# Will this change to a Trainium2 kernel pass its check?

The kernel runs 3 model parts in a row (persimmon, moonl, qwen317) on the 8 cores of one Trainium2 chip. It is written with Tile and Bass and kept as a source tree under src/, which a build step joins into one file. The check builds it, runs it in the instruction-level simulator with the race detector on, and compares the outputs with a reference. The source before the change passes.

## The change

~~~diff
--- a/src/common/job.py
+++ b/src/common/job.py
@@ -13,7 +13,7 @@
         self.early, self.late = tc.alloc_semaphore("section_open"), tc.alloc_semaphore("section_result")
         self.stream = Stream(self, depth=12)
         self.exchange = Exchange(self)
-        self.rank, self.rank_on_act = self.sp.partition_id(), self.act.partition_id()
+        self.rank = self.sp.partition_id()
         self.done, self.results, self.sends = None, [], 0
     @contextmanager
     def section(self):
--- a/src/persimmon/norm_in.py
+++ b/src/persimmon/norm_in.py
@@ -1,47 +1,52 @@
 from concourse import mybir
 from src.common.flip import flip_rows
 from src.common.norms import layer_stats, part_stats
-from src.common.order import hold
+from src.common.order import Ring, Slot, hold
 from src.persimmon.config import BLOCKS, EPS
 Op, Act = mybir.AluOpType, mybir.ActivationFunctionType
-ROWS = 48
-ON_ACT = (2, 5, 8, 11, 14)
-def columns(job):
+ON_ACT = (2, 3, 4, 5)
+def columns(job, landed):
     m = job.mem
     job.touch(m.norm_cols16, m.norm_cols)
-    hold(job.dve, *job.norm_cols_marks)
+    hold(job.dve, landed)
     job.norm_cols_ready = job.V.tick(job.dve.tensor_copy(m.norm_cols[:], m.norm_cols16[:]))
-def norm_half(job, half, arrived):
-    m, dve = job.mem, job.dve
-    x, out = getattr(m, f"rows{half}"), getattr(m, f"normed{half}")
-    job.touch(x, out, m.room)
-    hold(dve, *arrived)
-    parts = [(i, x[:, 512 * i : 512 * i + 512]) for i in range(4)]
-    last = part_stats(job, parts, m.room[:ROWS, :])
-    mean, scale, ready = layer_stats(job, last, EPS, m.room[:ROWS, :])
-    hold(dve, ready)
-    return job.V.tick(dve.tensor_scalar(out[:], x[:], mean, scale, Op.subtract, Op.mult))
-def flip_half(job, half, normed, banks):
-    m = job.mem
-    src, out = getattr(m, f"normed{half}"), getattr(m, f"firstT{half}")
-    job.touch(src, m.norm_cols)
-    hold(job.dve, job.norm_cols_ready)
-    hold(job.act, job.norm_cols_ready)
-    block = lambda k: src[:].rearrange("p (c k) -> p k c", k=BLOCKS)[:, k, :]
-    gain, bias = (lambda k: m.norm_cols[:, 0, k : k + 1]), (lambda k: m.norm_cols[:, 1, k : k + 1])
-    marks, _ = flip_rows(job, block, ROWS, BLOCKS, banks, out, gain, bias, (normed, job.tables_ready))
-    job.result([out], marks)
-def arrange(job, half):
-    m, marks = job.mem, []
-    src = getattr(m, f"first{half}")
-    job.touch(m.hT)
-    for k in range(BLOCKS):
-        dst = m.hT[:, k, 384 * half : 384 * half + 384].rearrange("p (t r i) -> p r t i", t=3, r=8)
-        part = src[:, :, k, :].rearrange("p r (t i) -> p r t i", i=16)
-        if k in ON_ACT:
-            marks.append(job.A.tick(job.act.activation(dst, part, Act.Copy)))
+class Entry:
+    def __init__(self, job):
+        m = job.mem
+        self.job, self.rooms, self.rows = job, Ring([Slot(m.room), Slot(m.room2)]), Ring([Slot(m.normed0), Slot(m.normed1)])
+        self.tile, self.flipped = {}, {}
+    def stats(self, t):
+        job, room, x = self.job, self.rooms.next(), getattr(self.job.mem, f"input{t}")
+        job.touch(room.t, x)
+        hold(job.dve, job.x_marks[t], room.free)
+        self.tile[t] = x, room, part_stats(job, [(i, x[:, 512 * i : 512 * i + 512]) for i in range(4)], room.t[:])
+    def root(self, t):
+        x, room, last = self.tile[t]
+        self.tile[t] = x, room, layer_stats(self.job, last, EPS, room.t[:])
+    def norm(self, t):
+        job, act, dve = self.job, self.job.act, self.job.dve
+        (x, room, (mean, scale, ready)), rows = self.tile[t], self.rows.next()
+        job.touch(rows.t)
+        if t in ON_ACT:
+            shift = room.t[:, 28:29]
+            hold(dve, ready)
+            shifted = job.V.tick(dve.tensor_scalar(shift, mean, scale, -1.0, Op.mult, Op.mult))
+            hold(act, shifted, rows.free)
+            room.free = job.A.tick(act.activation(rows.t[:], x[:], Act.Identity, bias=shift, scale=scale))
         else:
-            marks.append(job.V.tick(job.dve.tensor_copy(dst, part)))
-    job.result([src], [marks[-1], marks[-2]])
-    return marks
+            hold(dve, ready, rows.free)
+            room.free = job.V.tick(dve.tensor_scalar(rows.t[:], x[:], mean, scale, Op.subtract, Op.mult))
+        self.tile[t] = rows, room.free
+    def flip(self, t, banks):
+        job, m, (rows, normed) = self.job, self.job.mem, self.tile[t]
+        job.touch(m.norm_cols, m.hT, rows.t)
+        if t == 0:
+            hold(job.dve, job.norm_cols_ready)
+            hold(job.act, job.norm_cols_ready)
+        blocks = rows.t[:].rearrange("p (c k) -> p k c", k=BLOCKS)
+        out = m.hT[:, :, 128 * t : 128 * t + 128]
+        gain, bias = (lambda k: m.norm_cols[:, 0, k : k + 1]), (lambda k: m.norm_cols[:, 1, k : k + 1])
+        marks, rows.free = flip_rows(job, lambda k: blocks[:, k, :], 128, BLOCKS, banks, out, gain, bias, (normed, job.tables_ready))
+        self.flipped[t] = [marks[0]] * (BLOCKS // 2) + [marks[1]] * (BLOCKS // 2)
+        return rows.free
 
--- a/src/persimmon/opening.py
+++ b/src/persimmon/opening.py
@@ -7,47 +7,36 @@
 class Opening:
     def __init__(self, job):
         m = self.mem = job.mem
-        self.job = job
-        job.touch(m.rows0, m.rows1)
-        batches = [Batch(job, engine, f"own_rows{half}") for half, engine in enumerate((job.sp, job.act))]
-        for j in range(3):
-            for half, batch in enumerate(batches):
-                plan.load_own_rows(job, half, j, batch)
-        self.own = [[b.landed()] for b in batches]
-        plan.load_norm_columns(job)
-        job.wqkv_marks = [[], []]
+        self.job, job.x_marks, job.wqkv_marks = job, [], [[], []]
+        plan.load_tile(job, 0)
         plan.load_projections(job, 0)
+        plan.load_tile(job, 1)
         plan.load_projections(job, 1)
+        for t in range(2, 6):
+            plan.load_tile(job, t)
         tables.load(job)
-        self.rows, self.angles = Batch(job, job.act, "rows_landed"), Batch(job, job.act, "angles_landed")
+        columns, self.rows, self.angles = (Batch(job, job.act, f"{n}_landed") for n in ("columns", "rows", "angles"))
+        plan.load_norm_columns(job, columns)
         plan.load_rows(job, self.rows, self.angles)
+        plan.load_own_rows(job)
+        plan.load_weights(job)
         job.act.preload_act_table_set("natural_log_exp_and_others")
         norms.constants(job)
+        tables.cast(job)
+        norm_in.columns(job, columns.landed())
         job.v_marks, job.qkT_marks = [None] * 6, [None] * 6
         clear(job)
-        self.rotation, self.sets, self.full, self.flipped = Rotation(job), {}, {}, {}
-    def norm(self, half):
-        job, m = self.job, self.mem
-        normed = norm_in.norm_half(job, half, self.own[half])
-        if not half:
-            tables.cast(job)
-            norm_in.columns(job)
-        norm_in.flip_half(job, half, normed, m.banks[4:6] if half else m.banks[6:8])
+        self.entry, self.rotation, self.sets, self.full = norm_in.Entry(job), Rotation(job), {}, {}
     def spread(self, vectors):
         tables.vectors(self.job, vectors)
         spread_rows(self.job, self.rows.landed(), self.angles.landed(), self.mem.banks[6:8])
         turn_tables(self.job)
-    def arrange(self, half):
-        marks = norm_in.arrange(self.job, half)
-        if half:
-            plan.load_weights(self.job, marks[-2:])
-        self.flipped.update(dict.fromkeys(range(3 * half, 3 * half + 3), marks))
     def banks(self, t):
         return (self.mem.banks[t], self.mem.banks[3 + t]) if t < 3 else (self.mem.banks[1], self.mem.banks[3])
-    def all(self, t):
-        self.full[t] = project(self.job, t, self.flipped[t], *self.banks(t))
+    def part(self, t, blocks):
+        self.full[t] = project(self.job, t, self.entry.flipped[t], *self.banks(t), blocks)
     def quarter(self, t, i):
-        self.full[t] = project(self.job, t, self.flipped[t], *self.banks(t), range(4 * i, 4 * i + 4))
+        self.part(t, range(4 * i, 4 * i + 4))
     def begin(self, t):
         self.sets[t] = self.rotation.begin(t, self.full[t], *self.banks(t))
     def measure(self, t):
@@ -56,22 +45,42 @@
         self.rotation.finish(self.sets[t])
     def flip(self, t, bank):
         self.rotation.flip(t, self.sets[t], self.mem.banks[bank])
+    def enter(self, t):
+        return self.entry.flip(t, self.mem.banks[6:8])
+    def ready(self, t):
+        self.entry.root(t)
+        self.entry.norm(t)
+        if t < 5:
+            self.entry.stats(t + 1)
+    def around(self, t):
+        self.part(t, range(0, 8))
+        self.enter(t + 1)
+        self.part(t, range(8, 16))
     def projections(self, vectors):
-        self.arrange(0)
-        self.all(0)
+        self.entry.stats(0)
+        self.ready(0)
+        self.enter(0)
+        self.ready(1)
+        self.around(0)
         self.spread(vectors)
+        self.ready(2)
         self.begin(0)
-        self.all(1)
-        self.arrange(1)
+        self.around(1)
+        self.ready(3)
         self.measure(0)
         self.begin(1)
         self.finish(0)
-        self.all(2)
+        self.around(2)
+        self.ready(4)
         self.measure(1)
         self.begin(2)
         self.finish(1)
         self.flip(0, 7)
         tables.columns(self.job, self.mem.banks[6])
+        self.enter(4)
+        self.ready(5)
+    def last_tile(self):
+        plan.load_down(self.job, [self.enter(5)])
     def close(self):
         plan.load_bias_rows(self.job, [self.sets[5].summed, self.sets[5].ready])
         plan.load_base(self.job, [self.full[5]])
--- a/src/persimmon/plan.py
+++ b/src/persimmon/plan.py
@@ -10,8 +10,8 @@
 VECTORS = [f"persimmon_{n}" for n in ("g_m", "b_m", "b_up")]
 def place(mem):
     put = mem.place
-    put("first0", (128, 8, 16, 48), BF16, 0, (0, 0))
-    put("first1", (128, 8, 16, 48), BF16, 12288, (0, 0))
+    for t in range(6):
+        put(f"input{t}", (128, 2048), BF16, 4096 * t, (0, 0))
     put("gathered0", (128, 8, 16, 32), BF16, 24576, (1, 4))
     put("gathered1", (128, 8, 16, 16), BF16, 32768, (1, 4))
     put("gathered2", (128, 8, 16, 48), BF16, 36864, (1, 4))
@@ -21,7 +21,7 @@
     put("wqkv", (128, 3, 16, 256), BF16, 49152, (0, 0))
     put("wup", (128, 16, 1024), BF16, 73728, (0, 4))
     put("wdn0", (128, 2, 2048), BF16, 106496, (3, 6))
-    put("wdn1", (128, 6, 2048), BF16, 114688, (0, 6))
+    put("wdn1", (128, 6, 2048), BF16, 114688, (0.5, 6))
     put("qz", (128, 4, 768), BF16, 106496, (0, 2))
     put("wo", (128, 2, 2048), BF16, 139264, (0, 2))
     put("kT", (128, 2, 768), BF16, 147456, (1, 2))
@@ -42,8 +42,8 @@
     put("norm_cols16", (128, 2, 16), BF16, 179968, (0, 0))
     put("norm_cols", (128, 2, 16), F32, 180032, (0, 0))
     put("qkv_bias", (128, 768), BF16, 195072, (0.5, 0.5))
-    put("normed0", (48, 2048), BF16, 147456, (0, 0))
-    put("normed1", (48, 2048), BF16, 173056, (0, 0))
+    put("normed0", (128, 2048), BF16, 131072, (0, 0))
+    put("normed1", (128, 2048), BF16, 135168, (0, 0))
     put("table32", (128, 608), F32, 181248, (0, 0))
     put("vec_rows", (128, 128), BF16, 186048, (0, 0))
     put("base0", (49, 2048), BF16, 49152, (1, 2))
@@ -54,8 +54,6 @@
     attend.place(mem, "p_", 173056, (1, 2))
     for i in range(3):
         put(f"send{i}", (128, 2048), BF16, 181248 + 4096 * i, (1, 10))
-    put("firstT0", (128, 16, 48), BF16, 193536, (0, 0))
-    put("firstT1", (128, 16, 48), BF16, 195072, (0, 0))
     put("flipped0", (128, 16, 32), BF16, 193536, (1, 4))
     put("flipped1", (128, 16, 16), BF16, 194560, (1, 4))
     put("flipped2", (128, 16, 48), BF16, 195072, (1, 4))
@@ -70,11 +68,15 @@
     put("room", (128, 32), F32, 210528, (0, 11))
     put("room2", (128, 32), F32, 210656, (0, 11))
     put("eps", (128, 2), F32, 210784, (0, 11))
-def load_norm_columns(job):
+def load_tile(job, t):
+    x = getattr(job.mem, f"input{t}")
+    job.touch(x)
+    job.x_marks.append(job.stream.load(x[:], job.ins["persimmon_x"][128 * t : 128 * t + 128, :]))
+def load_norm_columns(job, batch):
     m, ins = job.mem, job.ins
     job.touch(m.norm_cols16)
-    cols = ((j, ins[f"persimmon_{n}"].rearrange("(p k) -> p k", k=16)) for j, n in enumerate(("g_a", "b_a")))
-    job.norm_cols_marks = [job.stream.load(m.norm_cols16[:, j, :], src) for j, src in cols]
+    for j, n in enumerate(("g_a", "b_a")):
+        batch.load(m.norm_cols16[:, j, :], ins[f"persimmon_{n}"].rearrange("(p k) -> p k", k=16))
 def load_projections(job, part):
     m, ks = job.mem, slice(8 * part, 8 * part + 8)
     job.touch(m.wqkv)
@@ -90,23 +92,31 @@
         at += src.shape[1]
     for j, n in enumerate(("cos", "sin")):
         angles.load(m.angles[:, j], ins[f"persimmon_{n}"].rearrange("(t p) c -> p t c", p=128))
-def load_weights(job, after):
+def load_weights(job):
     m, ins, load = job.mem, job.ins, job.stream.load
-    job.touch(m.wo, m.wup, m.wdn1)
+    job.touch(m.wo, m.wup)
     wo = ins["persimmon_w_o"].rearrange("(k p) c -> p k c", p=128)
-    job.wo_marks = [load(m.wo[:, k, :], wo[:, k, :], after) for k in range(2)]
+    job.wo_marks = [load(m.wo[:, k, :], wo[:, k, :]) for k in range(2)]
     wup = ins["persimmon_w_up"].rearrange("(k p) c -> p k c", p=128)
     job.wup_marks = [load(m.wup[:, 4 * k : 4 * k + 4, :], wup[:, 4 * k : 4 * k + 4, :]) for k in range(4)]
-    wdn = ins["persimmon_w_down"].rearrange("(k p) c -> p k c", p=128)
-    job.wdn_marks = [load(m.wdn1[:, 2 * k - 2 : 2 * k, :], wdn[:, 2 * k : 2 * k + 2, :]) for k in range(1, 4)]
+def load_down(job, after):
+    m = job.mem
+    job.touch(m.wdn1)
+    wdn = job.ins["persimmon_w_down"].rearrange("(k p) c -> p k c", p=128)
+    parts = ((m.wdn1[:, 2 * k - 2 : 2 * k, :], wdn[:, 2 * k : 2 * k + 2, :]) for k in range(1, 4))
+    job.wdn_marks = [job.stream.load(dst, src, after) for dst, src in parts]
 def load_down_rest(job, after):
     job.touch(job.mem.wdn0)
     wdn = job.ins["persimmon_w_down"].rearrange("(k p) c -> p k c", p=128)
     job.wdn_marks.append(job.stream.load(job.mem.wdn0[:], wdn[:, :2, :], after))
-def load_own_rows(job, half, j, batch):
-    rows, first = getattr(job.mem, f"rows{half}"), job.rank if batch.engine is job.sp else job.rank_on_act
-    row = first * 16 + 128 * (3 * half + j)
-    batch.load(rows[16 * j : 16 * j + 16, :], job.ins["persimmon_x"][bass.ds(row, 16), :])
+def load_own_rows(job):
+    m = job.mem
+    job.touch(m.rows0, m.rows1)
+    job.own_marks = [[], []]
+    for t in range(6):
+        rows, j = getattr(m, f"rows{t // 3}"), t % 3
+        src = job.ins["persimmon_x"][bass.ds(job.rank * 16 + 128 * t, 16), :]
+        job.own_marks[t // 3].append(job.stream.load(rows[16 * j : 16 * j + 16, :], src))
 def load_base(job, after):
     m, ins = job.mem, job.ins
     job.touch(m.base0)
--- a/src/persimmon/program.py
+++ b/src/persimmon/program.py
@@ -3,27 +3,22 @@
 from src.persimmon import attention, middle, mlp
 from src.persimmon.opening import Opening
 def opening(job, vectors):
-    m, x, waiting = job.mem, job.exchange, []
+    waiting = []
     def step():
         done = next(steps)
         if done:
             job.result([done[1]], done[2])
             waiting.append(done[:2])
-    with x.block([m.first0[:], m.first1[:]], sends=2):
-        with job.section():
-            first = Opening(job)
-            first.norm(0)
-        x.gather(m.first0[:], m.firstT0[:])
-        with job.section():
-            first.norm(1)
-        x.gather(m.first1[:], m.firstT1[:])
     with job.section():
+        first = Opening(job)
         first.projections(vectors)
         steps = attention.begin(job).tiles(range(6), job.send_rows)
         advance(steps, 2)
         for t in (3, 4, 5):
             for i in range(4):
                 first.quarter(t, i)
+                if (t, i) == (3, 0):
+                    first.last_tile()
                 step()
                 if i == 0:
                     first.flip(t - 2, 7)
@@ -40,9 +35,9 @@
         step()
         first.flip(5, 7)
         first.close()
-    return first.own, steps, waiting
-def attention_and_up(job, own, steps, waiting, begun, raised):
-    m, x = job.mem, job.exchange
+    return steps, waiting
+def attention_and_up(job, steps, waiting, begun, raised):
+    m, x, own = job.mem, job.exchange, job.own_marks
     received = m.numbered("recv", range(6))
     def sums(group, n, bank):
         return middle.sum_rows(job, group, own[0], Ring([m.banks[bank]]), range(n, n + 1), True)
~~~

## Review

Which byte ranges and phases does each tile of plan.py take, and who shares bytes with input0 to input5, normed0, normed1 and wdn1?

~~~text
$ cat -n src/persimmon/plan.py | sed -n '1,78p'
1	import concourse.bass as bass
2	from src.common import attend
3	from src.common.arena import BF16, F32
4	EIGHT = ("core_a", "core_b", "hbm")
5	SHARDS = {
6	    **{f"persimmon_w_{n}": (None, EIGHT) for n in ("q", "k", "v", "up")},
7	    **{f"persimmon_b_{n}": (EIGHT,) for n in ("q", "k", "v", "up")},
8	    **{f"persimmon_w_{n}": (EIGHT, None) for n in ("o", "down")},
9	}
10	VECTORS = [f"persimmon_{n}" for n in ("g_m", "b_m", "b_up")]
11	def place(mem):
12	    put = mem.place
13	    put("first0", (128, 8, 16, 48), BF16, 0, (0, 0))
14	    put("first1", (128, 8, 16, 48), BF16, 12288, (0, 0))
15	    put("gathered0", (128, 8, 16, 32), BF16, 24576, (1, 4))
16	    put("gathered1", (128, 8, 16, 16), BF16, 32768, (1, 4))
17	    put("gathered2", (128, 8, 16, 48), BF16, 36864, (1, 4))
18	    put("hT", (128, 16, 768), BF16, 24576, (0, 0))
19	    for i in range(6):
20	        put(f"recv{i}", (128, 2048), BF16, 4096 * i, (1, 11))
21	    put("wqkv", (128, 3, 16, 256), BF16, 49152, (0, 0))
22	    put("wup", (128, 16, 1024), BF16, 73728, (0, 4))
23	    put("wdn0", (128, 2, 2048), BF16, 106496, (3, 6))
24	    put("wdn1", (128, 6, 2048), BF16, 114688, (0, 6))
25	    put("qz", (128, 4, 768), BF16, 106496, (0, 2))
26	    put("wo", (128, 2, 2048), BF16, 139264, (0, 2))
27	    put("kT", (128, 2, 768), BF16, 147456, (1, 2))
28	    put("v", (128, 6, 256), BF16, 153600, (0, 2))
29	    put("hidT", (128, 8, 6, 128), BF16, 139264, (3, 6))
30	    for i in range(2):
31	        put(f"qk{i}", (128, 8, 64), F32, 156672 + 2048 * i, (0, 0))
32	        put(f"turned{i}", (128, 8, 64), F32, 160768 + 2048 * i, (0, 0))
33	        put(f"squares{i}", (128, 8, 64), F32, 164864 + 2048 * i, (0, 0))
34	        put(f"crossed{i}", (128, 8, 32), F32, 168960 + 1024 * i, (0, 0))
35	        put(f"qkr{i}", (128, 512), BF16, 171008 + 1024 * i, (0, 0))
36	        put(f"qk_sums{i}", (128, 16), F32, 180288 + 64 * i, (0, 1))
37	    put("turn_a", (128, 6, 2, 64), F32, 206432, (0.5, 0.5))
38	    put("turn_b", (128, 6, 2, 32), F32, 193536, (0.5, 0.5))
39	    put("angles", (128, 2, 6, 16), BF16, 177792, (0, 0))
40	    put("head_gain", (128, 2, 64), F32, 183744, (0, 0))
41	    put("small_rows", (1, 896), BF16, 184256, (0, 0))
42	    put("norm_cols16", (128, 2, 16), BF16, 179968, (0, 0))
43	    put("norm_cols", (128, 2, 16), F32, 180032, (0, 0))
44	    put("qkv_bias", (128, 768), BF16, 195072, (0.5, 0.5))
45	    put("normed0", (48, 2048), BF16, 147456, (0, 0))
46	    put("normed1", (48, 2048), BF16, 173056, (0, 0))
47	    put("table32", (128, 608), F32, 181248, (0, 0))
48	    put("vec_rows", (128, 128), BF16, 186048, (0, 0))
49	    put("base0", (49, 2048), BF16, 49152, (1, 2))
50	    put("res0", (48, 2048), F32, 156672, (1, 5))
51	    put("res1", (48, 2048), F32, 164864, (1, 7))
52	    for i in range(2):
53	        put(f"relu{i}", (128, 384), F32, 151552 + 1536 * i, (3, 4))
54	    attend.place(mem, "p_", 173056, (1, 2))
55	    for i in range(3):
56	        put(f"send{i}", (128, 2048), BF16, 181248 + 4096 * i, (1, 10))
57	    put("firstT0", (128, 16, 48), BF16, 193536, (0, 0))
58	    put("firstT1", (128, 16, 48), BF16, 195072, (0, 0))
59	    put("flipped0", (128, 16, 32), BF16, 193536, (1, 4))
60	    put("flipped1", (128, 16, 16), BF16, 194560, (1, 4))
61	    put("flipped2", (128, 16, 48), BF16, 195072, (1, 4))
62	    put("rows0", (48, 2048), BF16, 196608, (0, 11))
63	    put("rows1", (48, 2048), BF16, 200704, (0, 11))
64	    for t, at in enumerate((98304, 102400, 173056, 177152, 24576, 28672)):
65	        put(f"page{t}", (128, 2048), BF16, at, (9, 9) if t < 2 else (10, 10))
66	    put("table16", (128, 608), BF16, 204800, (0, 11))
67	    put("vec_cols", (128, 128), F32, 212032, (0, 11))
68	    put("bias_rows", (33, 2048), BF16, 206432, (1, 7))
69	    put("ones", (33, 128), BF16, 211776, (0, 7))
70	    put("room", (128, 32), F32, 210528, (0, 11))
71	    put("room2", (128, 32), F32, 210656, (0, 11))
72	    put("eps", (128, 2), F32, 210784, (0, 11))
73	def load_norm_columns(job):
74	    m, ins = job.mem, job.ins
75	    job.touch(m.norm_cols16)
76	    cols = ((j, ins[f"persimmon_{n}"].rearrange("(p k) -> p k", k=16)) for j, n in enumerate(("g_a", "b_a")))
77	    job.norm_cols_marks = [job.stream.load(m.norm_cols16[:, j, :], src) for j, src in cols]
78	def load_projections(job, part):
~~~

What do section, touch and result in src/common/job.py do, and does anything there still use rank_on_act?

~~~text
$ cat -n src/common/job.py | sed -n '1,37p'
1	from contextlib import contextmanager
2	from src.common.arena import Arena
3	from src.common.exchange import Exchange
4	from src.common.order import Clock, hold
5	from src.common.stream import Stream
6	class Job:
7	    def __init__(self, tc, ins, outs):
8	        self.tc, self.nc, self.ins, self.outs = tc, tc.nc, ins, outs
9	        nc = tc.nc
10	        self.pe, self.dve, self.act, self.pool, self.sp = nc.tensor, nc.vector, nc.scalar, nc.gpsimd, nc.sync
11	        self.P, self.V, self.A, self.G = (Clock(tc, f"{n}_count") for n in ("pe", "dve", "act", "pool"))
12	        self.mem = Arena(nc)
13	        self.early, self.late = tc.alloc_semaphore("section_open"), tc.alloc_semaphore("section_result")
14	        self.stream = Stream(self, depth=12)
15	        self.exchange = Exchange(self)
16	        self.rank, self.rank_on_act = self.sp.partition_id(), self.act.partition_id()
17	        self.done, self.results, self.sends = None, [], 0
18	    @contextmanager
19	    def section(self):
20	        self.done, self.results = {(self.early, 1): [], (self.late, 1): []}, []
21	        with self.tc.tile_critical(done=self.done):
22	            self.pe.nop().then_inc(self.early, 1)
23	            yield
24	            hold(self.pool, *self.results)
25	            self.pool.nop().then_inc(self.late, 1)
26	        self.done = None
27	    def send_rows(self):
28	        self.sends = self.sends % 3 + 1
29	        return getattr(self.mem, f"send{self.sends - 1}")
30	    def touch(self, *tensors):
31	        listed = self.done[self.early, 1]
32	        for t in tensors:
33	            if all(t.name != x.name for x in listed):
34	                listed.append(t[:])
35	    def result(self, tensors, marks):
36	        self.done[self.late, 1] += [t[:] for t in tensors]
37	        self.results += marks
~~~

In plan.py normed0, now 4096 bytes at 131072, and normed1 at 135168 lie inside wdn1 (114688 plus 24576), which moves to phase 0.5. job.py lists touched tensors for section release. How does a stream load wait, count and reuse its semaphores?

~~~text
$ cat -n src/common/stream.py | sed -n '1,21p'
1	from src.common.order import Mark, hold
2	class Stream:
3	    def __init__(self, job, depth):
4	        self.job, self.depth, self.count = job, depth, 0
5	        self.sems = [job.tc.alloc_semaphore(f"load{i}") for i in range(depth)]
6	    def load(self, dst, src, after=()):
7	        sp, lap, sem = self.job.sp, self.count // self.depth, self.sems[self.count % self.depth]
8	        if lap:
9	            sp.wait_ge(sem, 16 * lap)
10	        hold(sp, *after)
11	        sp.dma_start(dst, src).then_inc(sem, 16)
12	        self.count += 1
13	        return Mark(sem, 16 * lap + 16)
14	class Batch:
15	    def __init__(self, job, engine, name):
16	        self.engine, self.sem, self.count = engine, job.tc.alloc_semaphore(name), 0
17	    def load(self, dst, src):
18	        self.engine.dma_start(dst, src).then_inc(self.sem, 16)
19	        self.count += 1
20	    def landed(self):
21	        return Mark(self.sem, 16 * self.count)
~~~

What two values does flip_rows return, on which engines does it write its output, and which banks does it wait for?

~~~text
$ cat -n src/common/flip.py | sed -n '1,27p'
1	from concourse import mybir
2	from src.common.order import hold
3	Op, Act = mybir.AluOpType, mybir.ActivationFunctionType
4	def flip_rows(job, block, rows, blocks, banks, out, gain, bias=None, wait=(), keep=slice(None)):
5	    pe, half, marks = job.pe, (blocks + 1) // 2, []
6	    runs = lambda ap: ap.rearrange("p (j i) -> p j i", i=16)
7	    job.touch(job.mem.table16)
8	    hold(pe, *wait)
9	    for which, bank in enumerate(banks):
10	        ks = range(half) if which == 0 else range(half, blocks)
11	        job.touch(bank.pair)
12	        hold(pe, bank.free)
13	        for at, k in enumerate(ks):
14	            last = pe.transpose(bank.b16[:, rows * at : rows * at + rows], block(k), job.ident[:rows, :rows])
15	        full = job.P.tick(last)
16	        hold(job.dve if which else job.act, full)
17	        for at, k in enumerate(ks):
18	            piece, dst = runs(bank.b16[:, rows * at : rows * at + rows])[:, keep], runs(out[:, k, :])
19	            if which == 0:
20	                last = job.act.activation(dst, piece, Act.Identity, bias=bias(k) if bias else 0.0, scale=gain(k))
21	            elif bias:
22	                last = job.dve.tensor_scalar(dst, piece, gain(k), bias(k), Op.mult, Op.add)
23	            else:
24	                last = job.dve.tensor_scalar(dst, piece, gain(k), None, Op.mult)
25	        bank.free = (job.V if which else job.A).tick(last)
26	        marks.append(bank.free)
27	    return marks, full
~~~

Which columns of the room do part_stats and layer_stats write, and is column 28, the new shift, free of them?

~~~text
$ cat -n src/common/norms.py | sed -n '1,25p'
1	from concourse import mybir
2	from src.common.order import hold
3	Act = mybir.ActivationFunctionType
4	EPS = {1e-5: 0, 1e-6: 1}
5	def constants(job):
6	    job.touch(job.mem.eps)
7	    for eps, at in EPS.items():
8	        job.eps_ready = job.V.tick(job.dve.memset(job.mem.eps[:, at : at + 1], eps))
9	def inverse_root(job, out, src, scale, eps, ready, first=0):
10	    act, A = job.act, job.A
11	    job.touch(job.mem.eps)
12	    hold(act, ready, job.eps_ready)
13	    bias = job.mem.eps[first : first + out.shape[0], EPS[eps] : EPS[eps] + 1]
14	    last = A.tick(act.activation(out, src, Act.Ln, bias=bias, scale=scale))
15	    hold(act, last)
16	    return A.tick(act.activation(out, out, Act.Exp, scale=-0.5))
17	def part_stats(job, parts, room):
18	    for i, part in parts:
19	        last = job.V.tick(job.dve.bn_stats(room[:, 6 * i : 6 * i + 6], part))
20	    return last
21	def layer_stats(job, last, eps, room, first=0):
22	    dve, V = job.dve, job.V
23	    hold(dve, last)
24	    last = V.tick(dve.bn_aggr(room[:, 24:26], room[:, :24]))
25	    return room[:, 24:25], room[:, 26:27], inverse_root(job, room[:, 26:27], room[:, 25:26], 1.0, eps, last, first)
~~~

What does the old src/persimmon/opening.py order, and which lines remain after the change?

~~~text
$ cat -n src/persimmon/opening.py | sed -n '1,78p'
1	from src.common import norms, tables
2	from src.common.stream import Batch
3	from src.persimmon import norm_in, plan
4	from src.persimmon.qkv import project
5	from src.persimmon.rotate import Rotation, clear, spread_rows
6	from src.persimmon.rotate import tables as turn_tables
7	class Opening:
8	    def __init__(self, job):
9	        m = self.mem = job.mem
10	        self.job = job
11	        job.touch(m.rows0, m.rows1)
12	        batches = [Batch(job, engine, f"own_rows{half}") for half, engine in enumerate((job.sp, job.act))]
13	        for j in range(3):
14	            for half, batch in enumerate(batches):
15	                plan.load_own_rows(job, half, j, batch)
16	        self.own = [[b.landed()] for b in batches]
17	        plan.load_norm_columns(job)
18	        job.wqkv_marks = [[], []]
19	        plan.load_projections(job, 0)
20	        plan.load_projections(job, 1)
21	        tables.load(job)
22	        self.rows, self.angles = Batch(job, job.act, "rows_landed"), Batch(job, job.act, "angles_landed")
23	        plan.load_rows(job, self.rows, self.angles)
24	        job.act.preload_act_table_set("natural_log_exp_and_others")
25	        norms.constants(job)
26	        job.v_marks, job.qkT_marks = [None] * 6, [None] * 6
27	        clear(job)
28	        self.rotation, self.sets, self.full, self.flipped = Rotation(job), {}, {}, {}
29	    def norm(self, half):
30	        job, m = self.job, self.mem
31	        normed = norm_in.norm_half(job, half, self.own[half])
32	        if not half:
33	            tables.cast(job)
34	            norm_in.columns(job)
35	        norm_in.flip_half(job, half, normed, m.banks[4:6] if half else m.banks[6:8])
36	    def spread(self, vectors):
37	        tables.vectors(self.job, vectors)
38	        spread_rows(self.job, self.rows.landed(), self.angles.landed(), self.mem.banks[6:8])
39	        turn_tables(self.job)
40	    def arrange(self, half):
41	        marks = norm_in.arrange(self.job, half)
42	        if half:
43	            plan.load_weights(self.job, marks[-2:])
44	        self.flipped.update(dict.fromkeys(range(3 * half, 3 * half + 3), marks))
45	    def banks(self, t):
46	        return (self.mem.banks[t], self.mem.banks[3 + t]) if t < 3 else (self.mem.banks[1], self.mem.banks[3])
47	    def all(self, t):
48	        self.full[t] = project(self.job, t, self.flipped[t], *self.banks(t))
49	    def quarter(self, t, i):
50	        self.full[t] = project(self.job, t, self.flipped[t], *self.banks(t), range(4 * i, 4 * i + 4))
51	    def begin(self, t):
52	        self.sets[t] = self.rotation.begin(t, self.full[t], *self.banks(t))
53	    def measure(self, t):
54	        self.rotation.measure(self.sets[t])
55	    def finish(self, t):
56	        self.rotation.finish(self.sets[t])
57	    def flip(self, t, bank):
58	        self.rotation.flip(t, self.sets[t], self.mem.banks[bank])
59	    def projections(self, vectors):
60	        self.arrange(0)
61	        self.all(0)
62	        self.spread(vectors)
63	        self.begin(0)
64	        self.all(1)
65	        self.arrange(1)
66	        self.measure(0)
67	        self.begin(1)
68	        self.finish(0)
69	        self.all(2)
70	        self.measure(1)
71	        self.begin(2)
72	        self.finish(1)
73	        self.flip(0, 7)
74	        tables.columns(self.job, self.mem.banks[6])
75	    def close(self):
76	        plan.load_bias_rows(self.job, [self.sets[5].summed, self.sets[5].ready])
77	        plan.load_base(self.job, [self.full[5]])
78	        self.job.result([self.mem.hT], [self.full[5]])
~~~

Where do the rotation's set tiles, banks and marks get written and awaited in src/persimmon/rotate.py?

~~~text
$ cat -n src/persimmon/rotate.py | sed -n '1,80p'
1	from concourse import mybir
2	from src.common.norms import inverse_root
3	from src.common.order import Ring, hold
4	from src.persimmon.config import EPS, HEAD, SCALE, TILES, TURN
5	Op, Act = mybir.AluOpType, mybir.ActivationFunctionType
6	AX = mybir.AxisListType
7	PARTS = ((slice(0, TURN), slice(TURN, 2 * TURN), -1.0), (slice(TURN, 2 * TURN), slice(0, TURN), 1.0))
8	def spread_rows(job, landed, angles_landed, banks):
9	    m, pe = job.mem, job.pe
10	    job.touch(m.ones, m.small_rows, m.qkv_bias, m.head_gain, *(b.pair for b in banks))
11	    job.ones_ready = job.V.tick(job.dve.memset(m.ones[:], 1.0))
12	    hold(pe, job.ones_ready, landed)
13	    pe.matmul(banks[0].f32, m.ones[:1, :], m.small_rows[:, :512], start=True, stop=True)
14	    full = job.P.tick(pe.matmul(banks[1].f32[:, :384], m.ones[:1, :], m.small_rows[:, 512:], start=True, stop=True))
15	    hold(job.dve, full)
16	    banks[0].free = job.V.tick(job.dve.tensor_copy(m.qkv_bias[:, :512], banks[0].f32))
17	    hold(job.act, full)
18	    job.act.activation(m.qkv_bias[:, 512:], banks[1].f32[:, :256], Act.Copy)
19	    gains = m.head_gain[:].rearrange("p j e -> p (j e)")
20	    banks[1].free = job.A.tick(job.act.activation(gains, banks[1].f32[:, 256:384], Act.Copy))
21	    job.spread_marks = [banks[0].free, banks[1].free]
22	    job.angles_landed = angles_landed
23	def tables(job):
24	    m, pool, G = job.mem, job.pool, job.G
25	    job.touch(m.turn_a, m.turn_b, m.angles, m.head_gain)
26	    hold(pool, *job.spread_marks, job.angles_landed)
27	    cos, sin = m.angles[:, 0], m.angles[:, 1]
28	    for j, scale in ((0, SCALE), (1, 1.0)):
29	        every = lambda cut: m.head_gain[:, j, cut].unsqueeze(1).broadcast_to([128, TILES, cut.stop - cut.start])
30	        rest = slice(2 * TURN, HEAD)
31	        for to, other, sign in PARTS:
32	            pool.tensor_tensor(m.turn_a[:, :, j, to], cos, every(to), Op.mult)
33	            last = G.tick(pool.tensor_tensor(m.turn_b[:, :, j, to], sin, every(other), Op.mult))
34	            hold(pool, last)
35	            last = G.tick(pool.tensor_scalar(m.turn_b[:, :, j, to], m.turn_b[:, :, j, to], sign * scale, None, Op.mult))
36	        last = G.tick(pool.tensor_copy(m.turn_a[:, :, j, rest], every(rest)))
37	        if scale != 1.0:
38	            hold(pool, last)
39	            last = G.tick(pool.tensor_scalar(m.turn_a[:, :, j, :], m.turn_a[:, :, j, :], scale, None, Op.mult))
40	    job.turn_ready = last
41	def clear(job):
42	    m = job.mem
43	    job.touch(m.qz)
44	    for half in range(2):
45	        other = slice(64 - 64 * half, 128 - 64 * half)
46	        job.q_cleared = job.G.tick(job.pool.memset(m.qz[other, half::2, :], 0.0))
47	        hold(job.pool, job.q_cleared)
48	class Scratch:
49	    def __init__(self, m, i):
50	        self.qk, self.turned, self.squares = (getattr(m, f"{n}{i}") for n in ("qk", "turned", "squares"))
51	        self.crossed, self.qkr, self.sums = (getattr(m, f"{n}{i}") for n in ("crossed", "qkr", "qk_sums"))
52	        self.squared = self.reduced = self.summed = self.flipped = self.ready = None
53	class Rotation:
54	    def __init__(self, job):
55	        self.job, self.sets = job, Ring([Scratch(job.mem, i) for i in range(2)])
56	    def begin(self, t, full, qk_bank, v_bank):
57	        job, m, s = self.job, self.job.mem, self.sets.next()
58	        dve, act, pool = job.dve, job.act, job.pool
59	        job.touch(m.qkv_bias, m.v, m.turn_a, m.turn_b, qk_bank.pair, v_bank.pair)
60	        job.touch(s.qk, s.turned, s.squares, s.crossed)
61	        hold(dve, full, s.squared, s.summed, *job.spread_marks)
62	        flat = s.qk[:].rearrange("p h e -> p (h e)")
63	        qk = qk_bank.free = job.V.tick(dve.tensor_tensor(flat, qk_bank.f32, m.qkv_bias[:, :512], Op.add))
64	        hold(act, qk, s.reduced)
65	        s.squared = job.A.tick(act.activation(s.squares[:], s.qk[:], Act.Square))
66	        v_bank.free = job.V.tick(dve.tensor_tensor(m.v[:, t, :], v_bank.f32[:, :256], m.qkv_bias[:, 512:], Op.add))
67	        job.v_marks[t] = v_bank.free
68	        four = lambda ap: ap.rearrange("p (j h) e -> p j h e", j=2)
69	        spread = lambda ap: ap.unsqueeze(2).broadcast_to([128, 2, 4, ap.shape[-1]])
70	        hold(pool, qk, job.turn_ready, s.ready)
71	        turned = job.G.tick(pool.tensor_tensor(four(s.turned[:]), four(s.qk[:]), spread(m.turn_a[:, t]), Op.mult))
72	        for to, other, _ in PARTS:
73	            crossed = four(s.crossed[:, :, to])
74	            last = job.G.tick(pool.tensor_tensor(crossed, four(s.qk[:, :, other]), spread(m.turn_b[:, t, :, to]), Op.mult))
75	        hold(pool, turned, last)
76	        both = s.turned[:, :, : 2 * TURN]
77	        s.summed = job.G.tick(pool.tensor_tensor(both, both, s.crossed[:], Op.add))
78	        return s
79	    def measure(self, s):
80	        job, dve = self.job, self.job.dve
~~~

How does project in src/persimmon/qkv.py index its marks by block and open and close the accumulation?

~~~text
$ cat -n src/persimmon/qkv.py | sed -n '1,15p'
1	from src.common.order import hold
2	from src.persimmon.config import BLOCKS, COLS
3	def project(job, t, flipped, qk_bank, v_bank, blocks=range(BLOCKS)):
4	    m, pe = job.mem, job.pe
5	    job.touch(m.hT, m.wqkv, qk_bank.pair, v_bank.pair)
6	    if blocks.start == 0:
7	        hold(pe, qk_bank.free, v_bank.free)
8	    for k in blocks:
9	        hold(pe, flipped[k])
10	        if k % 8 == 0:
11	            hold(pe, *job.wqkv_marks[k // 8])
12	        rows, first, last = m.hT[:, k, 128 * t : 128 * t + 128], k == 0, k == BLOCKS - 1
13	        pe.matmul(qk_bank.f32, rows, m.wqkv[:, 0:2, k, :], start=first, stop=last)
14	        end = pe.matmul(v_bank.f32[:, :COLS], rows, m.wqkv[:, 2, k, :], start=first, stop=last)
15	    return job.P.tick(end)
~~~

flip.py lines 16 to 26 showed ACT copying out of the first bank (6) and DVE out of the second (7), and rotate.py lines 12 to 14 showed spread_rows writing both banks after a wait on ones_ready and landed, with no wait on bank.free. Does tables.vectors, called just ahead, make PE or DVE wait for ACT?

~~~text
$ cat -n src/common/tables.py | sed -n '1,54p'
1	import numpy as np
2	from src.common.arena import BF16, F32
3	from src.common.order import hold
4	from src.common.stream import Batch
5	P = 128
6	OUT_OF_SIGHT = -1e30
7	SEL = 80
8	SWAP = 2 * P + 2 * SEL + 16
9	OWN = SWAP + P
10	def load(job):
11	    table = np.zeros((P, OWN + 48), np.float32)
12	    table[:, :P] = np.eye(P)
13	    table[:, P : 2 * P] = np.where(np.arange(P)[:, None] >= np.arange(P)[None, :], 0.0, OUT_OF_SIGHT)
14	    table[np.arange(P), 2 * P + SEL + np.arange(P) % 16] = 1.0
15	    table[np.arange(P), SWAP + (np.arange(P) ^ 32)] = 1.0
16	    table[:48, OWN:], table[48, OWN:] = np.eye(48), 1.0
17	    source = job.nc.inline_tensor(table, name="tables")
18	    batch = Batch(job, job.act, "tables_landed")
19	    batch.load(job.mem.table32[:], source[:, :])
20	    job.table_landed = batch.landed()
21	def cast(job):
22	    m = job.mem
23	    job.touch(m.table32, m.table16)
24	    hold(job.dve, job.table_landed)
25	    job.tables_ready = job.V.tick(job.dve.tensor_copy(m.table16[:], m.table32[:]))
26	    job.ident = m.table16[:, :P]
27	    job.causal = m.table16[:, P : 2 * P]
28	def adder(job, tile, rows):
29	    start = 2 * P + SEL - 16 * tile
30	    return job.mem.table16[:, start : start + rows]
31	def own(job, rows):
32	    return job.mem.table16[:49, OWN : OWN + rows]
33	def swap(job):
34	    return job.mem.table16[:, SWAP : SWAP + P]
35	def vectors(job, names):
36	    m, at, first = job.mem, 0, {}
37	    job.touch(m.vec_rows)
38	    batch = Batch(job, job.act, "vectors_landed")
39	    for name in names:
40	        src = job.ins[name]
41	        n = src.shape[0] // P
42	        batch.load(m.vec_rows[at : at + n, :], src.rearrange("(n p) -> n p", p=P))
43	        first[name], at = at, at + n
44	    job.vec_first, job.vec_count, job.vec_landed = first, at, batch.landed()
45	def columns(job, bank):
46	    m, n = job.mem, job.vec_count
47	    job.touch(m.vec_rows, m.vec_cols, bank.pair)
48	    hold(job.pe, job.tables_ready, job.vec_landed, bank.free)
49	    flipped = job.P.tick(job.pe.transpose(bank.b16[:, :n], m.vec_rows[:n, :], job.ident[:n, :n]))
50	    hold(job.dve, flipped)
51	    bank.free = job.cols_ready = job.V.tick(job.dve.tensor_copy(m.vec_cols[:, :n], bank.b16[:, :n]))
52	def column(job, name, k):
53	    at = job.vec_first[name] + k
54	    return job.mem.vec_cols[:, at : at + 1]
~~~

tables.py lines 35 to 44 put only DMA starts on ACT and no wait on PE or DVE, and ones is written by DVE, so no line read makes PE's matmul into bank 6 in spread_rows wait for ACT's copies of enter(1). How does the race detector in lib decide that two accesses are unordered?

~~~text
$ grep -rnE '[Rr]ace.?(detect|check)|vector.?clock|happens.?before' lib/concourse
(library or docs, not printed)
~~~

The detector's rule was not shown, the grep pointing to lib/concourse/race_detector.pyi line 2. Does that file describe the ordering?

~~~text
$ cat -n lib/concourse/race_detector.pyi | sed -n '1,80p'
(library or docs, not printed)
~~~

Do the docs state how a race is judged for PSUM?

~~~text
$ grep -rnE 'race detect|race_condition|races? (is|are)|data race|RaceCondition' docs
(library or docs, not printed)
~~~

The stub's lines 44 to 49 and the grep hit at memories/02-psum.md line 206 answered that two engines on one PSUM bank, within one quadrant of 32 partitions and with nothing ordering them, are reported whatever the bytes. Does the check report ACT's copies of enter(1) against PE's matmul in spread_rows on bank 6?

## Verdict

1. The change moves the entry norm and flips into the section of the projections; enter(t) uses banks 6 and 7.
2. wdn1 now covers normed0 and normed1 in the same section, but load_down waits for enter(5)'s last transpose; the earlier transposes stand ahead on PE.
3. norms.py lines 17 to 25 leave room column 28 alone; room.free and rows.free are held before reuse.
4. Heaviest: around(0) runs enter(1), where ACT reads bank 6 (flip.py lines 16 to 26). spread follows, and tables.vectors adds no wait on PE or DVE.
5. rotate.py lines 11 to 13 hold PE for ones_ready and the row DMA alone, then write bank 6. ones_ready follows DVE's copies out of bank 7, not ACT's out of bank 6.
6. part(0, 8..15) waits for enter(0)'s DVE mark and wqkv. Nothing between enter(1) and spread's matmul holds bank 6's free mark.
7. Before, the flip over banks 6 and 7 lay in an earlier section, and all(0), ahead of spread, made PE wait for arrange(0)'s marks, ACT's among them.
8. The detector reports unordered accesses of two engines to one bank within one quadrant, so this should fire.

Forecast: data race.

## The check

~~~text
tile_stack_persimmon_moonl_qwen317.py: 43 modules, 2175 lines
E   concourse.bass_interp.WorkerRaceCondition: Worker process crashed during simulation: 1 (exit code 1), 2 (exit code 1), 3 (exit code 1), 4 (exit code 1), 5 (exit code 1), 6 (exit code 1), 7 (exit code 1), 8 (exit code 1)
E   Worker 1 raised bass_rust.PsumBankConflict: PSUM bank conflict (core 0): PE WRITE(pair3) and the earlier Activation READ(pair3) both use PSUM bank 6, partitions 0-31, and nothing orders them: the earlier instruction is Activation instruction #30 and engine PE is only synchronized with Activation instructions through #22. Two engines may not access one 2048-byte PSUM bank within the same 32-partition quadrant at the same time, reads included and whether or not their bytes overlap (here partitions 0-127 on Activation and 0-127 on PE): the bank is one single-ported RAM per partition and the hardware does not arbitrate. On trn2 the NEFF runs to completion and NRT reports TRAINIUM_NC_ERROR_TYPE_PSUM_COLLISION (NRT_EXEC_COMPLETED_WITH_ERR, code 1004), a colliding read can return corrupted data and a colliding Activation or DVE write is mostly dropped; measured for every pairing of a PE write, an Activation read or write and a DVE read or write in one block, clean across quadrants and across banks. Order the two with a semaphore wait, or put them on different banks. (neuron-cc's schedul
E   Prior Instruction I-449 : ACT Activation out=[dt.bfloat16@timed_kernel/hT_105_set+5504:[[12288, 128], [1, 128]]] in=[dt.bfloat16@pair3_set+896:[[2048, 128], [1, 128]], dt.float32@timed_kernel/norm_cols_139_set+23:[[32, 128], [1, 1]], dt.float32@timed_kernel/norm_cols_139_set+7:[[32, 128], [1, 1]], 0] func=ActivationFunctionType.Identity  update:S[act_count]++1 layer=timed_kernel
E   Current Instruction I-504 :  PE Matmult wait:S[rows_landed]>=80 out=[dt.float32@pair3_set:[[1024, 128], [1, 512]]] in=[dt.bfloat16@timed_kernel/small_rows_137_set:[[896, 1], [1, 512]], dt.bfloat16@timed_kernel/ones_174_set:[[128, 1], [1, 128]]] start_tensor_calc=True stop_tensor_calc=True tile_size=(32, 128) tile_position=(0, 0)  layer=timed_kernel
E   Prior READ AP: PhysicalAccessPattern(ap=[[2048, 128], [1, 128]], offset=896, dtype=dt.bfloat16, dynamic_ap_info=None, memref='pair3', memsetref='pair3_set', shape_register=None, bass_ap=None)
E   Current WRITE AP: PhysicalAccessPattern(ap=[[1024, 128], [1, 512]], offset=0, dtype=dt.float32, dynamic_ap_info=None, memref='pair3', memsetref='pair3_set', shape_register=None, bass_ap=None)
E   Prior Instruction Traceback:
E     File "test_sim_stack_persimmon_moonl_qwen317.py", line 1161, in test_tile_stack_persimmon_moonl_qwen317
E       _rtest()
E     File "test_sim_stack_persimmon_moonl_qwen317.py", line 867, in test_tile_stack_persimmon_moonl_qwen317
E       _ret = tile_stack_persimmon_moonl_qwen317_kernel(tc, ins, outs)
E     File "src/main.py:9, in tile_stack_persimmon_moonl_qwen317_kernel
E       schedule__run(common_job__Job(tc, ins, outs))
E     File "src/schedule.py:23, in schedule__run
E       opened = persimmon_program__opening(job, schedule__VECTORS)
E     File "src/persimmon/program.py:14, in persimmon_program__opening
E       first.projections(vectors)
E     File "src/persimmon/opening.py:64, in projections
E       self.around(0)
E     File "src/persimmon/opening.py:57, in around
E       self.enter(t + 1)
E     File "src/persimmon/opening.py:49, in enter
E       return self.entry.flip(t, self.mem.banks[6:8])
E     File "src/persimmon/norm_in.py:49, in flip
E       marks, rows.free = common_flip__flip_rows(job, lambda k: blocks[:, k, :], 128, persimmon_config__BLOCKS, banks, out, gain, bias, (normed, job.tables_ready))
E     File "src/common/flip.py:20, in common_flip__flip_rows
E       last = job.act.activation(dst, piece, common_flip__Act.Identity, bias=bias(k) if bias else 0.0, scale=gain(k))
E   Current Instruction Traceback:
E     File "test_sim_stack_persimmon_moonl_qwen317.py", line 1161, in test_tile_stack_persimmon_moonl_qwen317
E       _rtest()
E     File "test_sim_stack_persimmon_moonl_qwen317.py", line 867, in test_tile_stack_persimmon_moonl_qwen317
E       _ret = tile_stack_persimmon_moonl_qwen317_kernel(tc, ins, outs)
E     File "src/main.py:9, in tile_stack_persimmon_moonl_qwen317_kernel
E       schedule__run(common_job__Job(tc, ins, outs))
E     File "src/schedule.py:23, in schedule__run
E       opened = persimmon_program__opening(job, schedule__VECTORS)
E     File "src/persimmon/program.py:14, in persimmon_program__opening
E       first.projections(vectors)
E     File "src/persimmon/opening.py:65, in projections
E       self.spread(vectors)
...
E       persimmon_rotate__spread_rows(self.job, self.rows.landed(), self.angles.landed(), self.mem.banks[6:8])
E     File "src/persimmon/rotate.py:13, in persimmon_rotate__spread_rows
E       pe.matmul(banks[0].f32, m.ones[:1, :], m.small_rows[:, :512], start=True, stop=True)
E   (The other workers' errors are in this exception's `raised`, and on stderr.)
1 failed
~~~

## Finding the cause

I-504, PE's matmul of src/persimmon/rotate.py line 13, is reported against I-449, ACT's copy of src/common/flip.py line 20 out of bank 6, called from enter(1). Does a wait of PE for the free marks of banks 6 and 7 let the kernel pass?

The message names PSUM bank 6 (pair3): PE's matmul in spread_rows (src/persimmon/rotate.py line 13) writes it, while ACT's copy in flip_rows (src/common/flip.py line 20) reads it, and PE is synchronised with Activation instructions through #22 only, not #30. around(0) in src/persimmon/opening.py runs enter(1), whose first bank, 6, is read by ACT; spread comes next. Line 12 of rotate.py holds PE for ones_ready, a DVE tick, and for the row DMA, but not for bank.free, which flip.py line 25 sets to ACT's tick. The change set it off by placing enter(1) ahead of spread with no PE wait for ACT's copies between them; before it, all(0), ahead of spread, made PE wait for arrange(0)'s marks, ACT's among them, which come after the flip's copies out of bank 6.

~~~diff
--- a/src/persimmon/rotate.py
+++ b/src/persimmon/rotate.py
@@ -9,7 +9,7 @@
     m, pe = job.mem, job.pe
     job.touch(m.ones, m.small_rows, m.qkv_bias, m.head_gain, *(b.pair for b in banks))
     job.ones_ready = job.V.tick(job.dve.memset(m.ones[:], 1.0))
-    hold(pe, job.ones_ready, landed)
+    hold(pe, job.ones_ready, landed, *(b.free for b in banks))
     pe.matmul(banks[0].f32, m.ones[:1, :], m.small_rows[:, :512], start=True, stop=True)
     full = job.P.tick(pe.matmul(banks[1].f32[:, :384], m.ones[:1, :], m.small_rows[:, 512:], start=True, stop=True))
     hold(job.dve, full)
~~~

PE now waits for ACT's last copy out of bank 6 and DVE's last copy out of bank 7 before the two spread matmuls. Both marks come from instructions issued earlier, so no cycle arises. The check likely passes.

~~~text
tile_stack_persimmon_moonl_qwen317.py: 43 modules, 2175 lines
Relative error of output 0 in the simulator: 3.857e-03
Relative error of output 1 in the simulator: 5.337e-03
Relative error of output 2 in the simulator: 5.160e-03
1 passed
~~~

## Why

In the changed kernel, around(0) runs enter(1) ahead of spread, in one section. There flip_rows in src/common/flip.py has ACT copy out of PSUM bank 6, and spread_rows in src/persimmon/rotate.py later has PE write that bank, holding PE for ones_ready, a DVE tick, and rows_landed. Neither covers enter(1)'s copies on ACT: the first run ended in PsumBankConflict on bank 6, with PE synchronized with Activation through #22 but not #30. Adding the free marks of banks 6 and 7 to that hold made the check pass; the run does not separate the two marks.

Here spread_rows without a wait for bank.free held while PE waited, between the flip through bank 6 and spread, for arrange(0)'s later marks on ACT, failed with enter(1) ahead of it and no such wait between, and held there once PE waited for the free marks.

Read before the verdict: src/persimmon/plan.py:1-78, src/common/job.py:1-37, src/common/stream.py:1-21, src/common/flip.py:1-27, src/common/norms.py:1-25, src/persimmon/opening.py:1-78, src/persimmon/rotate.py:1-80, src/persimmon/qkv.py:1-15, src/common/tables.py:1-54, lib/concourse/race_detector.pyi:1-80.
